# Will this change to a Trainium2 kernel pass its check?

The kernel runs 3 model parts in a row (gpt2xl, stablelm, starcoder3) on the 8 cores of one Trainium2 chip. It is written with Tile and Bass and kept as a source tree under src/, which a build step joins into one file. The check builds it, runs it in the instruction-level simulator with the race detector on, and compares the outputs with a reference. The source before the change passes.

## The change

~~~diff
--- a/src/common/gemm.py
+++ b/src/common/gemm.py
@@ -1,4 +1,4 @@
-def chain(m, s, out, bank, pairs, *ready, before=None):
+def chain(m, s, out, bank, pairs, *ready):
     m.pe.wait(*ready, *bank.freed)
     n = len(pairs)
     for k, (lhsT, rhs) in enumerate(pairs):
@@ -10,4 +10,16 @@
             seen.add(t.tensor.name)
             s.last(m.pe, t)
     return mark
+def twins(m, s, rows, cols, bank, pairs, *ready):
+    parts = [bank.f32[a:a + rows, 0:cols] for a in (0, 64)]
+    m.pe.wait(*ready, *bank.freed)
+    n = len(pairs)
+    for k, (lhsT, rhs) in enumerate(pairs):
+        inst = m.nc.tensor.matmul(parts[k % 2], lhsT, rhs, start=k < 2, stop=k >= n - 2, tile_position=(0, 64 * (k % 2)))
+    mark, seen = m.pe.tick(inst), set()
+    for t in (bank.f32, *(t for pair in pairs for t in pair)):
+        if t.tensor.name not in seen:
+            seen.add(t.tensor.name)
+            s.last(m.pe, t)
+    return parts, mark
 
--- a/src/gpt2xl/attention.py
+++ b/src/gpt2xl/attention.py
@@ -8,14 +8,18 @@
         odd, even = m.bank[6 + n % 2], m.bank[6 + (n + 1) % 2]
         if n + 1 < len(UNITS):
             half, slot = UNITS[n + 1]
-            maxes[n + 1] = scores.row_max(m, s, slot, half, m.bank[0:3], ())
+            maxes[n + 1] = scores.row_max(m, s, slot, half, m.bank[0:3], 0)
         if 0 <= n < len(UNITS):
             half, slot = UNITS[n]
             row = scores.max_row(m, s, slot, half, odd, (maxes[n],))
         if 0 <= n - 1 < len(UNITS):
             ph, ps = UNITS[n - 1]
             _, read[n - 1] = scores.mixed(m, s, ps, ph, m.PT[(n - 1) % 2], even, m.rinv[n % 2], probs[n - 1])
+        if n + 1 < len(UNITS) and UNITS[n + 1][0]:
+            half, slot = UNITS[n + 1]
+            maxes[n + 1] = scores.row_max(m, s, slot, half, m.bank[0:3], 1)
         if 0 <= n < len(UNITS):
+            half, slot = UNITS[n]
             probs[n] = scores.probabilities(m, s, slot, half, m.PT[n % 2], m.bank[3:6], row, (read.get(n - 2),))
 def run_a(m, state):
     with section(m, "attend_a") as s:
--- a/src/gpt2xl/front.py
+++ b/src/gpt2xl/front.py
@@ -2,7 +2,7 @@
 from src.common.lines import section
 from src.gpt2xl import config as c
 from src.gpt2xl import loads, norm1, pads, qkv, vectors
-ORDER = "S0 S1 C0 S2 T0 V0 C1 S3 T1 C2 S4 T2 V1 V2 C3 S5 T3 Q00 Q01 C4 T4 K00 K01 C5 T5 V3 V4 Q10 V5 Q11 K10 K11".split()
+ORDER = "S0 S1 C0 S2 T0 V0 C1 S3 T1 C2 S4 T2 V1 V2 C3 S5 T3 C4 Q00 T4 C5 Q01 T5 K00 K01 V3 V4 Q10 V5 Q11 K10 K11".split()
 def start(m):
     m.pid = m.nc.sync.partition_id()
     with section(m, "start") as s:
@@ -48,5 +48,5 @@
                 cols = cols or consts.turned(m, s, m.stage1b, m.cols1, 26, 4, bank, stage)
                 ready = [mark for i in range(3) for mark in turned[3 * b + i]]
                 wt, dst, bias = (m.wq, m.QT, 26) if step[0] == "Q" else (m.wk, m.KTr, 28)
-                qkv.heads(m, s, wt, dst, bias, b, int(step[2]), bank, w[step[0]], cols, *ready)
+                qkv.heads(m, s, wt, dst, bias, b, int(step[2]), bank, cols, w[step[0]], *ready)
 
--- a/src/gpt2xl/qkv.py
+++ b/src/gpt2xl/qkv.py
@@ -2,7 +2,7 @@
 from src.gpt2xl import config as c
 ACT = mybir.ActivationFunctionType
 ALU = mybir.AluOpType
-def heads(m, s, w, dst, bias, half, mt, bank, *ready):
+def heads(m, s, w, dst, bias, half, mt, bank, cols, *ready):
     nc = m.nc
     ps = bank.f32[:, 0:c.HALF]
     m.pe.wait(*ready, *bank.freed)
@@ -10,9 +10,9 @@
         inst = nc.tensor.matmul(ps, w[:, k, 128 * mt:128 * mt + 128], m.hT[half][:, k, :], start=k == 0, stop=k == c.KT - 1)
     mark = m.pe.tick(inst)
     col, t = m.cols1[:, bias + mt:bias + mt + 1], dst[half]
-    m.act.wait(mark, *ready)
+    m.act.wait(mark, cols)
     a = m.act.tick(nc.scalar.activation(t[0:64, 2 * mt, :], ps[0:64, :], ACT.Identity, bias=col[0:64, :]))
-    m.dve.wait(mark, *ready)
+    m.dve.wait(mark, cols)
     d = m.dve.tick(nc.vector.tensor_scalar(t[0:64, 2 * mt + 1, :], ps[64:128, :], col[64:128, :], None, ALU.add))
     bank.freed = (a, d)
     s.last(m.pe, w, bank.f32, m.hT[half])
--- a/src/gpt2xl/scores.py
+++ b/src/gpt2xl/scores.py
@@ -10,12 +10,11 @@
             out.append((i, 0, c.HALF, 0))
         out.append((i, half, 128 * (i + 1), half))
     return out
-def row_max(m, s, slot, half, banks, ready):
-    nc, used = m.nc, 0
-    for i, kh, n, col in pieces(half):
+def row_max(m, s, slot, half, banks, part):
+    nc, todo, mark = m.nc, pieces(half), None
+    for used, (i, kh, n, col) in list(enumerate(todo))[3 * part:3 * part + 3]:
         bank = banks[used % len(banks)]
-        used += 1
-        m.pe.wait(*ready, *bank.freed)
+        m.pe.wait(*bank.freed)
         last = kh == half
         inst = nc.tensor.matmul(bank.f32[:, 0:n], m.QT[half][:, slot, 128 * i:128 * i + 128], m.KTr[kh][:, slot, 0:n], start=True, stop=not last)
         if last:
@@ -26,7 +25,7 @@
         bank.freed = (mark,)
         s.last(m.pe, bank.f32, m.QT[half], m.KTr[kh], m.ident, m.mask_qk)
         s.last(m.dve, bank.f32, m.negm, m.mx)
-    if half:
+    if half and part:
         m.dve.wait(mark)
         mark = m.dve.tick(nc.vector.tensor_reduce(m.negm[:, slot, 3:6], m.mx, AX.X, ALU.max, negate=True))
         s.last(m.dve, m.negm, m.mx)
--- a/src/schedule.py
+++ b/src/schedule.py
@@ -1,3 +1,4 @@
+from concourse import mybir
 from src.common import consts, exchange, warm
 from src.common.lines import section
 from src.common.stream import tiled
@@ -91,8 +92,9 @@
     with section(m, "hidden_b") as s:
         names = ((m.w3[:, :, 0:384], "w_q"), (m.w3[:, :, 384:416], "w_k"), (m.w3[:, :, 416:448], "w_v"))
         weights(m, s, [(t, "starcoder3_" + name) for t, name in names])
-        m.stream.load(s, m.b3, [(m.b3[:, a:a + n], m.ins["starcoder3_" + name][None, :]) for a, name, n in ((0, "b_q", 384), (384, "b_k", 32), (416, "b_v", 32))])
-        m.stream.load(s, m.bo3, [(m.bo3, m.ins["starcoder3_b_o"][None, :])])
+        wide = lambda name: m.ins["starcoder3_" + name][None, :].partition_broadcast(24)
+        m.stream.load(s, m.b3w, [(m.b3w[:, a:a + n], wide(name)) for a, name, n in ((0, "b_q", 384), (384, "b_k", 32), (416, "b_v", 32))])
+        m.stream.load(s, m.bo3w, [(m.bo3w, wide("b_o"))])
         for f in range(3, c2.FT):
             hidden2.run(m, s, f, m.bank[4 + 2 * (f % 2):6 + 2 * (f % 2)])
         down2.pad(m, s)
@@ -105,6 +107,8 @@
         enter3.gather_parts(m, x, n)
     down2.scatter(m, x, 0)
     with section(m, "rows3") as s:
+        m.act.tick(m.nc.scalar.activation(m.warm, m.minus_half, mybir.ActivationFunctionType.Exp))
+        s.last(m.act, m.warm, m.minus_half)
         for n in range(2):
             down2.chunk(m, s, 1, n, m.bank[4 + n])
         mark = enter3.rows(m, s, m.bank[0:4])
@@ -117,34 +121,32 @@
 def starcoder3(m, x):
     ready = stablelm_down(m, x)
     with section(m, "project3") as s:
-        warm.keep(m, s, m.bank[7], 4)
         h3 = enter3.turn(m, s, ready, m.bank[0])
-        warm.keep(m, s, m.bank[7], 7)
+        warm.keep(m, s, m.bank[7], 6)
         project3.run(m, s, h3, m.bank[1])
+        output3.residual(m, s)
+        warm.keep(m, s, m.bank[7], 16)
     project3.scatter(m, x)
     down2.scatter(m, x, 1)
-    with section(m, "finish2") as s:
-        warm.keep(m, s, m.bank[7], 8)
-        down2.finish(m, s, m.bank[2:6])
-        warm.keep(m, s, m.bank[7], 12)
-    down2.send(m, x)
     with section(m, "attend3") as s:
         ready = rotary3.run(m, s, m.bank[0])
         past, new = m.bank[1:3], m.bank[3]
         views, marks = scores3.raw(m, s, ready, past, new)
-        m.sp.wait(marks[1])
         warm.keep(m, s, m.bank[7], 3)
         mark = scores3.minus_max(m, s, views, marks, new, past, m.bank[0])
         warm.keep(m, s, m.bank[7], 2)
         marks = scores3.exponentials(m, s, views, mark, new, past)
-        warm.keep(m, s, m.bank[7], 6)
+        warm.keep(m, s, m.bank[7], 3)
         values3.run(m, s, marks, m.bank[4], m.bank[5])
-        warm.keep(m, s, m.bank[7], 18)
-    down2.store(m)
     values3.gather(m, x)
+    with section(m, "finish2") as s:
+        down2.finish(m, s, m.bank[0:4])
+        warm.keep(m, s, m.bank[7], 7)
+    down2.send(m, x)
     with section(m, "output3") as s:
         output3.run(m, s, m.bank[6])
     output3.send(m, x)
+    down2.store(m)
 def phase(m, sems, outs, *stages):
     with exchange.opened(m, outs, sems) as cc:
         x = exchange.Phase(m, cc)
--- a/src/starcoder3/enter.py
+++ b/src/starcoder3/enter.py
@@ -30,6 +30,7 @@
 def centre(m, s, mark):
     mark = norm.scales(m, s, m.mv3, c.EPS, norm.aggregate(m, s, m.st3, m.mv3, 4, mark, again=2))
     ready = [norm.centred(m, s, line, m.xhat3[:, a:b], m.x3[:, a:b], m.mv3, mark) for line, a, b in ((m.dve, 0, 1280), (m.act, 1280, 2048))]
+    m.pool.wait(*ready)
     whole = m.pool.tick(m.nc.gpsimd.tensor_copy(m.x3[:, 2048:3072], m.x3[:, 0:1024]))
     s.last(m.pool, m.x3)
     m.stream.load(s, m.x3own, [(m.x3own, m.x3[:, bass.ds(m.pid * 384, 384)])], whole, reads=(m.x3,))
--- a/src/starcoder3/output.py
+++ b/src/starcoder3/output.py
@@ -8,12 +8,15 @@
         src = m.mixall.rearrange("p c (g t x) -> p g x c t", g=2, t=3)[:, g]
         marks.append(m.dve.tick(v.tensor_copy(m.mixc[:, 12 * g:12 * g + 12, :].rearrange("p x (c t) -> p x c t", c=8), src)))
     s.last(m.dve, m.mixall, m.mixc)
-    ps = bank.f32[0:24, 0:384]
-    pairs = [(m.mixc[:, h, :], m.wo3[:, h, :]) for h in range(24)] + [(m.ones[0:1, 0:24], m.bo3)]
-    m.dve.wait(gemm.chain(m, s, ps, bank, pairs, *marks))
-    mark = m.dve.tick(v.tensor_tensor(m.y3, ps, m.x3own, ALU.add))
+    (low, high), mark = gemm.twins(m, s, 24, 384, bank, [(m.mixc[:, h, :], m.wo3[:, h, :]) for h in range(24)], *marks)
+    m.dve.wait(mark)
+    m.dve.wait(m.dve.tick(v.tensor_tensor(m.y3f, low, m.x3b, ALU.add)))
+    mark = m.dve.tick(v.tensor_tensor(m.y3, high, m.y3f, ALU.add))
     bank.freed = (mark,)
-    s.last(m.dve, m.y3, m.x3own, bank.f32)
+    s.last(m.dve, m.y3, m.y3f, m.x3b, bank.f32)
+def residual(m, s):
+    m.pool.tick(m.nc.gpsimd.tensor_tensor(m.x3b, m.x3own, m.bo3w, ALU.add))
+    s.last(m.pool, m.x3b, m.x3own, m.bo3w)
 def send(m, x):
     x.gather(m.y2all, m.y3, "R t n -> S t (R n)")
     m.nc.sync.dma_start(m.outs[2], m.y2all)
--- a/src/starcoder3/plan.py
+++ b/src/starcoder3/plan.py
@@ -14,6 +14,8 @@
     m.xhat3 = p("xhat3", "D", 14336, [24, 2048])
     m.y3 = p("y3", "D", 0, [24, 384])
     m.x3own = p("x3own", "D", 1024, [24, 384])
+    m.x3b = p("x3b", "H", 0, [24, 384], F32)
+    m.y3f = p("y3f", "H", 1536, [24, 384], F32)
     m.mixc = p("mixc", "D", 18432, [128, 24, 24])
     m.h3T = p("h3T", "G", 8192, [128, c.KT, 24])
     m.q3 = p("q3", "B", 0, [24, 448], F32)
@@ -31,13 +33,13 @@
     m.snb = p("snb", "B", 7328, [3, 72])
     m.diag = p("diag", "B", 7488, [72, 72])
     m.neg72 = p("neg72", "B", 7648, [72, 1], F32)
-    m.bo3 = p("bo3", "B", 7680, [1, 384])
+    m.bo3w = p("bo3w", "B", 7680, [24, 384])
     m.P3 = p("P3", "G", 0, [128, c.NJ, c.NS])
     m.pnew = p("pnew", "G", 1600, [3, 72])
     m.mixT3 = p("mixT3", "G", 1792, [128, 72])
     m.rs = p("rs", "G", 1984, [128, 72], F32)
     m.mixall = p("mixall", "G", 2304, [128, 8, 72])
-    m.b3 = p("b3", "F", 17792, [1, 448])
+    m.b3w = p("b3w", "F", 17792, [24, 448])
     m.gained3 = p("gained3", "D", 4096, [128, c.KT, 24], F32)
     m.mv3 = p("mv3", "K", 2272, [24, 4], F32)
     m.cosb = p("cosb", "K", 3040, [72, 64])
--- a/src/starcoder3/project.py
+++ b/src/starcoder3/project.py
@@ -1,10 +1,14 @@
-from src.common import flip, gemm
+from concourse import mybir
+from src.common import gemm
 from src.starcoder3 import config as c
+ALU = mybir.AluOpType
 def run(m, s, ready, bank):
-    ps = bank.f32[0:24, 0:448]
-    pairs = [(m.h3T[:, k, :], m.w3[:, k, :]) for k in range(c.KT)] + [(m.ones[0:1, 0:24], m.b3)]
-    mark = gemm.chain(m, s, ps, bank, pairs, ready)
-    flip.copied(m, s, m.dve, m.q3, ps, mark, bank)
+    (low, high), mark = gemm.twins(m, s, 24, 448, bank, [(m.h3T[:, k, :], m.w3[:, k, :]) for k in range(c.KT)], ready)
+    m.dve.wait(mark)
+    m.dve.wait(m.dve.tick(m.nc.vector.tensor_tensor(m.q3, low, m.b3w, ALU.add)))
+    mark = m.dve.tick(m.nc.vector.tensor_tensor(m.q3, high, m.q3, ALU.add))
+    bank.freed = (mark,)
+    s.last(m.dve, m.q3, m.b3w, bank.f32)
 def scatter(m, x):
     x.scatter(m.q72, m.q3[:, 0:384].rearrange("t (h e) -> t h e", h=3), "R (S t) h e -> S (R t h) e")
     x.scatter(m.kn, m.q3[:, 384:416], "R (S t) n -> S t (R n)")
~~~

## Review

The diff splits row_max in src/gpt2xl/scores.py into two parts, and part 0 of a unit with half 1 now skips the closing reduce while max_row and mixed run in between. This look, taken from that hunk, asks which tiles row_max writes, what it returns, and which tiles max_row, mixed and probabilities read or overwrite.

~~~text
$ cat -n src/gpt2xl/scores.py | sed -n '1,80p'
1	from concourse import mybir
2	from src.gpt2xl import config as c
3	ACT = mybir.ActivationFunctionType
4	ALU = mybir.AluOpType
5	AX = mybir.AxisListType
6	def pieces(half):
7	    out = []
8	    for i in range(3):
9	        if half:
10	            out.append((i, 0, c.HALF, 0))
11	        out.append((i, half, 128 * (i + 1), half))
12	    return out
13	def row_max(m, s, slot, half, banks, ready):
14	    nc, used = m.nc, 0
15	    for i, kh, n, col in pieces(half):
16	        bank = banks[used % len(banks)]
17	        used += 1
18	        m.pe.wait(*ready, *bank.freed)
19	        last = kh == half
20	        inst = nc.tensor.matmul(bank.f32[:, 0:n], m.QT[half][:, slot, 128 * i:128 * i + 128], m.KTr[kh][:, slot, 0:n], start=True, stop=not last)
21	        if last:
22	            inst = nc.tensor.matmul(bank.f32[:, n - 128:n], m.ident, m.mask_qk, start=False, stop=True)
23	        m.dve.wait(m.pe.tick(inst))
24	        out = m.mx[:, i, col:col + 1] if half else m.negm[:, slot, i:i + 1]
25	        mark = m.dve.tick(nc.vector.tensor_reduce(out, bank.f32[:, 0:n], AX.X, ALU.max, negate=not half))
26	        bank.freed = (mark,)
27	        s.last(m.pe, bank.f32, m.QT[half], m.KTr[kh], m.ident, m.mask_qk)
28	        s.last(m.dve, bank.f32, m.negm, m.mx)
29	    if half:
30	        m.dve.wait(mark)
31	        mark = m.dve.tick(nc.vector.tensor_reduce(m.negm[:, slot, 3:6], m.mx, AX.X, ALU.max, negate=True))
32	        s.last(m.dve, m.negm, m.mx)
33	    return mark
34	def max_row(m, s, slot, half, bank, ready):
35	    nc = m.nc
36	    ps = bank.bf16[0:1, 512:896]
37	    m.pe.wait(*ready, *bank.freed)
38	    for i in range(3):
39	        col = 3 * half + i
40	        inst = nc.tensor.transpose(ps[:, 128 * i:128 * i + 128], m.negm[:, slot, col:col + 1], m.ident)
41	    m.act.wait(m.pe.tick(inst))
42	    mark = m.act.tick(nc.scalar.copy(m.QT[half][64:65, slot, :], ps))
43	    bank.freed = (mark,)
44	    s.last(m.pe, bank.f32, m.negm, m.ident)
45	    s.last(m.act, bank.f32, m.QT[half])
46	    return mark
47	def probabilities(m, s, slot, half, PT, banks, row, free):
48	    nc, used = m.nc, 0
49	    m.act.wait(*free)
50	    for j in range(3 * half + 3):
51	        bank = banks[used % len(banks)]
52	        used += 1
53	        d = j - 3 * half
54	        lo = max(0, d) * 128
55	        m.pe.wait(row, *bank.freed)
56	        inst = nc.tensor.matmul(bank.f32[:, lo:c.HALF], m.KTr[j // 3][:, slot, 128 * (j % 3):128 * (j % 3) + 128],
57	                                m.QT[half][:, slot, lo:c.HALF], start=True, stop=d < 0)
58	        if d >= 0:
59	            inst = nc.tensor.matmul(bank.f32[:, lo:lo + 128], m.ident, m.mask_kq, start=False, stop=True)
60	        m.act.wait(m.pe.tick(inst))
61	        mark = m.act.tick(nc.scalar.activation(PT[:, j, lo:c.HALF], bank.f32[:, lo:c.HALF], ACT.Exp, scale=0.125))
62	        bank.freed = (mark,)
63	        s.last(m.pe, bank.f32, m.KTr[j // 3], m.QT[half], m.ident, m.mask_kq)
64	        s.last(m.act, bank.f32, PT)
65	    return mark
66	def mixed(m, s, slot, half, PT, bank, rinv, ready):
67	    nc = m.nc
68	    ps = bank.f32[:, 0:195].rearrange("p (i e) -> p i e", i=3)
69	    m.pe.wait(ready, *bank.freed)
70	    for i in range(3):
71	        b = 3 * half + i
72	        for j in range(b + 1):
73	            inst = nc.tensor.matmul(ps[:, i, :], PT[:, j, 128 * i:128 * i + 128], m.V[:, j, slot, :], start=j == 0, stop=j == b)
74	    pe = m.pe.tick(inst)
75	    m.dve.wait(pe)
76	    m.dve.wait(m.dve.tick(nc.vector.reciprocal(rinv, ps[:, :, 64])))
77	    mark = m.dve.tick(nc.vector.tensor_tensor(m.mix[half][:, :, 64 * slot:64 * slot + 64], ps[:, :, 0:64],
78	                                              rinv.unsqueeze(2).to_broadcast([128, 3, 64]), ALU.mult))
79	    bank.freed = (mark,)
80	    s.last(m.pe, PT, m.V, bank.f32)
~~~

Lines 23-33 show that for half 1 row_max collects maxima in m.mx and reduces m.mx to m.negm at line 31; after the change mixed runs in between and writes rinv (line 76) and m.mix (line 77). Hazards so far: an overwrite of m.mx, row 64 of m.QT, the dropped waits in heads, and new tiles in starcoder3. From these names: where are mx, rinv, negm, mix, PT and QT placed?

~~~text
$ grep -rnE 'm\.(mx|rinv|negm|mix|PT|QT|KTr|V|cols1|hT|wq|wk) = |"(mx|rinv|negm|mix|PT|QT|KTr|hT)|mask_qk|UNITS' src
src/starcoder3/plan.py:17:    m.mixc = p("mixc", "D", 18432, [128, 24, 24])
src/starcoder3/plan.py:30:    m.mx3 = [p(f"mx3{i}", "B", 6848 + 160 * i, [128, 72]) for i in range(3)]
src/starcoder3/plan.py:37:    m.mixT3 = p("mixT3", "G", 1792, [128, 72])
src/starcoder3/plan.py:39:    m.mixall = p("mixall", "G", 2304, [128, 8, 72])
src/common/tables.py:5:    m.mask_qk = p("mask_qk", "K", 256, [128, 128])
src/common/tables.py:8:    m.cols1 = p("cols1", "K", 1024, [128, 64], F32)
src/common/consts.py:9:    g.memset(m.mask_qk, 0.0)
src/common/consts.py:10:    g.affine_select(m.mask_qk, m.mask_qk, [[-1, 128]], ALU.is_ge, NEVER, base=0, channel_multiplier=1)
src/gpt2xl/plan.py:5:    m.hT = [p(f"hT{h}", "D", h * 9984, [128, c.KT, c.HALF]) for h in range(2)]
src/gpt2xl/plan.py:11:    m.PT = [p(f"PT{i}", "F", 7680 + 4608 * i, [128, 6, c.HALF]) for i in range(2)]
src/gpt2xl/plan.py:12:    m.mix = [p(f"mix{h}", "F", 16896 + 1536 * h, [128, 3, 256]) for h in range(2)]
src/gpt2xl/plan.py:13:    m.mixown = p("mixown", "F", 0, [96, 8, 192])
src/gpt2xl/plan.py:14:    m.mix24 = p("mix24", "F", 3072, [96, 8, 64])
src/gpt2xl/plan.py:15:    m.mixT = p("mixT", "F", 4096, [128, c.KT, 96])
src/gpt2xl/plan.py:19:    m.QT = [p(f"QT{h}", "G", 3072 * h, [128, c.SLOTS, c.HALF]) for h in range(2)]
src/gpt2xl/plan.py:20:    m.KTr = [p(f"KTr{h}", "G", 6144 + 3072 * h, [128, c.SLOTS, c.HALF]) for h in range(2)]
src/gpt2xl/plan.py:21:    m.V = p("V", "G", 12288, [128, c.BLOCKS, c.SLOTS, 65])
src/gpt2xl/plan.py:38:    m.mx = p("mx", "K", 1760, [128, 3, 2], F32)
src/gpt2xl/plan.py:39:    m.negm = p("negm", "K", 2432, [128, c.SLOTS, c.BLOCKS])
src/gpt2xl/plan.py:40:    m.rinv = [p(f"rinv{i}", "K", at, [128, 3], F32) for i, at in enumerate((2496, 2240))]
src/gpt2xl/attention.py:4:UNITS = [(h, s) for h in range(2) for s in range(c.SLOTS)]
src/gpt2xl/attention.py:9:        if n + 1 < len(UNITS):
src/gpt2xl/attention.py:10:            half, slot = UNITS[n + 1]
src/gpt2xl/attention.py:12:        if 0 <= n < len(UNITS):
src/gpt2xl/attention.py:13:            half, slot = UNITS[n]
src/gpt2xl/attention.py:15:        if 0 <= n - 1 < len(UNITS):
src/gpt2xl/attention.py:16:            ph, ps = UNITS[n - 1]
src/gpt2xl/attention.py:18:        if 0 <= n < len(UNITS):
src/gpt2xl/attention.py:25:        steps(m, s, 5, len(UNITS) + 1, state)
src/gpt2xl/scores.py:22:            inst = nc.tensor.matmul(bank.f32[:, n - 128:n], m.ident, m.mask_qk, start=False, stop=True)
src/gpt2xl/scores.py:27:        s.last(m.pe, bank.f32, m.QT[half], m.KTr[kh], m.ident, m.mask_qk)
~~~

The grep places mx at region K byte 1760 (24 bytes), negm at 2432, rinv at 2496 and 2240, each pairwise apart, so mixed itself does not overwrite mx through rinv. Following src/gpt2xl/plan.py:38, this look asks which other gpt2xl tiles lie in regions B, F, G and K, and which of them also hold bytes 1760 to 1784 of K.

~~~text
$ cat -n src/gpt2xl/plan.py | sed -n '1,60p'
1	from src.common.arena import F32
2	from src.gpt2xl import config as c
3	def place(m):
4	    p = m.arena.place
5	    m.hT = [p(f"hT{h}", "D", h * 9984, [128, c.KT, c.HALF]) for h in range(2)]
6	    m.h2T = [p(f"h2T{h}", "D", h * 9984, [128, 8, c.KT, 48]) for h in range(2)]
7	    m.recv = [p(f"recv{b}", "D", b * 3200, [128, c.D]) for b in range(c.BLOCKS)]
8	    m.wq, m.wk, m.wv = (p(f"w{n}", "E", 6656 * i, [128, c.KT, 256]) for i, n in enumerate("qkv"))
9	    m.xt = [p(f"xt{b}", "A", 3200 * b, [128, c.D]) for b in range(c.BLOCKS)]
10	    m.xhat = [p(f"centred{i}", "F", 3072 + 3200 * i, [128, c.D]) for i in range(3)]
11	    m.PT = [p(f"PT{i}", "F", 7680 + 4608 * i, [128, 6, c.HALF]) for i in range(2)]
12	    m.mix = [p(f"mix{h}", "F", 16896 + 1536 * h, [128, 3, 256]) for h in range(2)]
13	    m.mixown = p("mixown", "F", 0, [96, 8, 192])
14	    m.mix24 = p("mix24", "F", 3072, [96, 8, 64])
15	    m.mixT = p("mixT", "F", 4096, [128, c.KT, 96])
16	    m.xhat2 = p("xhat2", "F", 7680, [96, c.D])
17	    m.h2own = p("h2own", "F", 10880, [128, 2, c.KT, 48])
18	    m.part = [p(f"part{b}", "F", 3200 * b, [128, c.D]) for b in range(c.BLOCKS)]
19	    m.QT = [p(f"QT{h}", "G", 3072 * h, [128, c.SLOTS, c.HALF]) for h in range(2)]
20	    m.KTr = [p(f"KTr{h}", "G", 6144 + 3072 * h, [128, c.SLOTS, c.HALF]) for h in range(2)]
21	    m.V = p("V", "G", 12288, [128, c.BLOCKS, c.SLOTS, 65])
22	    m.hid = [p(f"hid{h}", "G", 5376 * h, [128, c.FT, c.HALF]) for h in range(2)]
23	    m.y0 = p("y0own", "G", 10752, [96, c.D])
24	    m.xres = p("xres", "H", 0, [96, c.D], F32)
25	    m.wo = p("wo", "A", 0, [128, c.KT, c.D])
26	    m.wup = p("wup", "B", 0, [128, c.KT, c.FF])
27	    m.wdn = p("wdn", "B", 20800, [128, 6, c.D])
28	    m.wdn6 = p("wdn6", "B", 40000, [128, 400])
29	    m.wup6 = p("wup6", "F", 13408, [128, c.KT, 128])
30	    m.xown = p("xown", "D", 0, [96, c.D])
31	    m.rowb = p("rowb", "D", 3200, [96, c.D])
32	    m.rowd = p("rowd", "G", 10752, [96, c.D])
33	    m.stage1 = p("stage1", "H", 0, [26, 128])
34	    m.stage1b = p("stage1b", "H", 256, [4, 128])
35	    m.stage1c = p("stage1c", "H", 512, [33, 128])
36	    m.st = [p(f"st{i}", "K", at, [128, 4, 6], F32) for i, at in enumerate((2304, 2112))]
37	    m.mv = [p(f"mv{i}", "K", at, [128, 4], F32) for i, at in enumerate((2400, 2208))]
38	    m.mx = p("mx", "K", 1760, [128, 3, 2], F32)
39	    m.negm = p("negm", "K", 2432, [128, c.SLOTS, c.BLOCKS])
40	    m.rinv = [p(f"rinv{i}", "K", at, [128, 3], F32) for i, at in enumerate((2496, 2240))]
41	    m.bv = p("bv", "K", 2528, [128, 256])
~~~

The unit placements of mx, rinv and negm are known from the earlier grep; the diff also adds x3b and y3f in region H, bo3w in B and b3w in F with 24 rows instead of 1. From those names in src/starcoder3/plan.py: which tiles anywhere in src lie in regions H, K and B or in F above byte 16000?

~~~text
$ grep -rnE 'p\(f?"[A-Za-z0-9_{}]+", "(H|K|B)"|p\(f?"[A-Za-z0-9_{}]+", "F"|p = |def p\(|def place|def tile' src
src/main.py:18:def tile_stack_gpt2xl_stablelm_starcoder3_kernel(tc, ins, outs):
src/starcoder3/plan.py:3:def place(m):
src/starcoder3/plan.py:4:    p = m.arena.place
src/starcoder3/plan.py:8:    m.y0odd = p("y0odd", "B", 16896, [64, 1600])
src/starcoder3/plan.py:9:    m.w3 = p("w3", "B", 20800, [128, c.KT, 448])
src/starcoder3/plan.py:19:    m.q3 = p("q3", "B", 0, [24, 448], F32)
src/starcoder3/plan.py:20:    m.q72 = p("q72", "B", 1792, [72, 128], F32)
src/starcoder3/plan.py:21:    m.kn = p("kn", "B", 2304, [3, 256], F32)
src/starcoder3/plan.py:22:    m.vn = p("vn", "B", 3328, [3, 256], F32)
src/starcoder3/plan.py:23:    m.vnb = p("vnb", "B", 4352, [3, 256])
src/starcoder3/plan.py:24:    m.turn = [p(f"turn{i}", "B", 4864 + 512 * i, [72, 128], F32) for i in range(2)]
src/starcoder3/plan.py:26:    m.qr = p("qr", "B", 5888, [72, 128])
src/starcoder3/plan.py:27:    m.kr = p("kr", "B", 6144, [3, 256])
src/starcoder3/plan.py:28:    m.qT3 = p("qT3", "B", 6656, [128, 72])
src/starcoder3/plan.py:29:    m.kT3 = p("kT3", "B", 6816, [128, 2, 3])
src/starcoder3/plan.py:30:    m.mx3 = [p(f"mx3{i}", "B", 6848 + 160 * i, [128, 72]) for i in range(3)]
src/starcoder3/plan.py:31:    m.snb = p("snb", "B", 7328, [3, 72])
src/starcoder3/plan.py:32:    m.diag = p("diag", "B", 7488, [72, 72])
src/starcoder3/plan.py:33:    m.neg72 = p("neg72", "B", 7648, [72, 1], F32)
src/starcoder3/plan.py:34:    m.bo3 = p("bo3", "B", 7680, [1, 384])
src/starcoder3/plan.py:40:    m.b3 = p("b3", "F", 17792, [1, 448])
src/starcoder3/plan.py:42:    m.mv3 = p("mv3", "K", 2272, [24, 4], F32)
src/starcoder3/plan.py:43:    m.cosb = p("cosb", "K", 3040, [72, 64])
src/starcoder3/plan.py:44:    m.sinb = p("sinb", "K", 3168, [72, 64])
src/starcoder3/plan.py:45:    m.ss = p("ss", "K", 3296, [72, 2, 64], F32)
src/starcoder3/plan.py:46:    m.st3 = p("st3", "K", 1952, [24, 6, 6], F32)
src/starcoder3/plan.py:47:    m.pick8 = p("pick8", "K", 3808, [64, 24])
src/starcoder3/plan.py:48:    m.mask3 = p("mask3", "K", 3872, [3, 2, 3, 12])
src/starcoder3/rotary.py:22:    tp = bank.bf16
src/common/arena.py:28:    def place(self, name, zone, at, shape, dtype=BF16):
src/common/lines.py:4:        self.name, self.e, self.sem, self.step = name, engine, m.tc.alloc_semaphore("line_" + name), step
src/common/lines.py:46:    m.pe, m.act, m.dve, m.pool, m.sp = (
src/common/stream.py:18:def tiled(dst, src):
src/common/tables.py:2:def place(m):
src/common/tables.py:3:    p = m.arena.place
src/common/tables.py:4:    m.ident = p("ident", "K", 0, [128, 128])
src/common/tables.py:5:    m.mask_qk = p("mask_qk", "K", 256, [128, 128])
src/common/tables.py:6:    m.mask_kq = p("mask_kq", "K", 512, [128, 128])
src/common/tables.py:7:    m.ones = p("ones", "K", 768, [128, 128])
src/common/tables.py:8:    m.cols1 = p("cols1", "K", 1024, [128, 64], F32)
(84 lines in all)
~~~

The gpt2xl page shows K 1760 named by mx, with st, mv, negm, rinv and bv from 2112 upward; the wider grep was cut at 40 lines, so region H is not fully listed. It pointed to src/common/lines.py:4, where a line allocates its semaphore. This look, following section and s.last in the diff, asks how tick, wait and last count and order engines.

~~~text
$ cat -n src/common/lines.py | sed -n '1,75p'
1	from contextlib import contextmanager
2	class Line:
3	    def __init__(self, m, name, engine, step=1):
4	        self.name, self.e, self.sem, self.step = name, engine, m.tc.alloc_semaphore("line_" + name), step
5	        self.n, self.seen, self.part = 0, {}, None
6	    def tick(self, inst):
7	        inst.then_inc(self.sem, self.step)
8	        self.n += self.step
9	        return self, self.n, self.part
10	    def wait(self, *marks):
11	        for mark in marks:
12	            if mark is None or mark[2] != self.part or self.seen.get(mark[0].name, 0) >= mark[1]:
13	                continue
14	            self.seen[mark[0].name] = mark[1]
15	            self.e.wait_ge(mark[0].sem, mark[1])
16	    def mark(self):
17	        return self, self.n, self.part
18	    def settle(self):
19	        self.wait(self.mark())
20	class Section:
21	    def __init__(self, m, serial):
22	        self.m, self.ends, self.serial = m, {}, serial
23	    def last(self, line, *tensors):
24	        for t in tensors:
25	            name = t.tensor.name
26	            self.ends.setdefault(name, [self.m.arena.whole[name], {}])[1][line.name] = (line, line.n)
27	    def fill(self, done):
28	        for t, by in self.ends.values():
29	            for line, n in by.values():
30	                done.setdefault((line.sem, n), []).append(t)
31	        for line in self.m.lines:
32	            if line.n:
33	                done.setdefault((line.sem, line.n), [])
34	@contextmanager
35	def section(m, name):
36	    done, s = {}, Section(m, m.sections)
37	    m.sections += 1
38	    for line in m.lines:
39	        line.n, line.seen, line.part = 0, {}, s.serial
40	    with m.tc.tile_critical(name=name, done=done):
41	        yield s
42	        s.fill(done)
43	def make(m):
44	    nc = m.nc
45	    m.sections = 0
46	    m.pe, m.act, m.dve, m.pool, m.sp = (
47	        Line(m, n, e) for n, e in (("pe", nc.tensor), ("act", nc.scalar), ("dve", nc.vector), ("pool", nc.gpsimd), ("sp", nc.sync)))
48	    m.lines = [m.pe, m.act, m.dve, m.pool, m.sp]
~~~

lines.py answered: wait skips a count already seen, counts restart per section, it adds no wait of an engine for its own tick unless the code asks for one, as row_max line 30 does. Open hazard: the DVE reduce of unit n+1 reading m.mx, then part 0 of the next unit overwriting it, with mixed no longer between. From that: do docs order same-engine overwrites?

~~~text
$ grep -rnE 'same[- ]engine|program order|in[- ]order|write[- ]after[- ]read|WAR\b|pipelin' docs
(library or docs, not printed)
~~~

It pointed to docs/trainium-docs/engines/02-vector-engine.md lines 313-325, the last of which treats a read after a write on one engine; overwrites after a read were not settled by those lines. The detector decides the m.mx hazard. This look asks where lib defines the race detector and how it treats two accesses of one engine.

~~~text
$ grep -rnE '[Rr]ace_?[Dd]etect|detect_races|RaceDetector|same.engine|relaxed_order|write.after.read|\bWAR\b' lib/concourse
(library or docs, not printed)
~~~

It pointed to lib/concourse/race_detector.pyi from line 2 to the class at line 112. Those hits did not show how one engine's accesses are ordered. This look, taken there, asks whether an engine's own earlier read counts as finished when its next instruction writes, which decides the DVE overwrite of m.mx by part 0 of the next unit.

~~~text
$ cat -n lib/concourse/race_detector.pyi | sed -n '1,80p'
(library or docs, not printed)
~~~

The stub's first 80 lines describe PSUM bank conflicts and race classes but did not show how an engine's own read against its next write is treated. The m.mx overwrite is therefore still open. Which lines of docs speak of races, overwrites or reads of one engine without a semaphore?

~~~text
$ grep -rnE 'RaceCondition|race detector|race_detector|overwrit.{0,60}(engine|read)|(same|own|one) engine.{0,80}(wait|semaphore|order|race)|anti-dep|relaxed ordering' docs
(library or docs, not printed)
~~~

It pointed to docs/trainium-docs/engines/02-vector-engine.md lines 325-354, on consecutive DVE operations without a semaphore and on held Vector instructions. Which pairs of DVE accesses to one address, read then write included, does the page say need a wait? That decides the m.mx overwrite between line 31 and line 25.

~~~text
$ cat -n docs/trainium-docs/engines/02-vector-engine.md | sed -n '311,358p'
(library or docs, not printed)
~~~

Those lines did not settle an overwrite after a read; line 30 waits before the reduce reads m.mx, so it orders that read after the writes, not the later overwrite after the read. Still open from the diff: the removed before parameter, tile_position, m.warm, and region H under x3b and y3f. Which lines use or place these?

~~~text
$ grep -rnE ', "H",|before|tile_position|m\.(warm|minus_half|x3own|bo3|b3)\b' src
src/starcoder3/output.py:12:    pairs = [(m.mixc[:, h, :], m.wo3[:, h, :]) for h in range(24)] + [(m.ones[0:1, 0:24], m.bo3)]
src/starcoder3/output.py:14:    mark = m.dve.tick(v.tensor_tensor(m.y3, ps, m.x3own, ALU.add))
src/starcoder3/output.py:16:    s.last(m.dve, m.y3, m.x3own, bank.f32)
src/starcoder3/project.py:5:    pairs = [(m.h3T[:, k, :], m.w3[:, k, :]) for k in range(c.KT)] + [(m.ones[0:1, 0:24], m.b3)]
src/starcoder3/plan.py:16:    m.x3own = p("x3own", "D", 1024, [24, 384])
src/starcoder3/plan.py:34:    m.bo3 = p("bo3", "B", 7680, [1, 384])
src/starcoder3/plan.py:40:    m.b3 = p("b3", "F", 17792, [1, 448])
src/starcoder3/enter.py:35:    m.stream.load(s, m.x3own, [(m.x3own, m.x3[:, bass.ds(m.pid * 384, 384)])], whole, reads=(m.x3,))
src/schedule.py:61:def block(m, x, b, banks, before=None):
src/schedule.py:63:        if before:
src/schedule.py:64:            before(s)
src/schedule.py:94:        m.stream.load(s, m.b3, [(m.b3[:, a:a + n], m.ins["starcoder3_" + name][None, :]) for a, name, n in ((0, "b_q", 384), (384, "b_k", 32), (416, "b_v", 32))])
src/schedule.py:95:        m.stream.load(s, m.bo3, [(m.bo3, m.ins["starcoder3_b_o"][None, :])])
src/common/norm.py:22:    m.pool.wait(m.pool.tick(g.tensor_tensor(mv[:, 2:3], mv[:, 1:2], m.minus_half[lo:lo + n, :], ALU.pow)))
src/common/norm.py:24:    s.last(m.pool, mv, m.minus_half)
src/common/gemm.py:1:def chain(m, s, out, bank, pairs, *ready, before=None):
src/common/tables.py:11:    m.minus_half = p("minus_half", "K", 1792, [128, 1], F32)
src/common/tables.py:13:    m.warm = p("warm", "K", 2304, [128, 1], F32)
src/common/tables.py:14:    m.stage2 = p("stage2", "H", 768, [80, 128])
src/common/consts.py:14:    g.memset(m.minus_half, -0.5)
src/common/consts.py:16:    m.nc.scalar.activation(m.warm, m.minus_half, mybir.ActivationFunctionType.Exp)
src/gpt2xl/down.py:13:                                                tile_position=(32 * n, 0))))
src/gpt2xl/plan.py:24:    m.xres = p("xres", "H", 0, [96, c.D], F32)
src/gpt2xl/plan.py:33:    m.stage1 = p("stage1", "H", 0, [26, 128])
src/gpt2xl/plan.py:34:    m.stage1b = p("stage1b", "H", 256, [4, 128])
src/gpt2xl/plan.py:35:    m.stage1c = p("stage1c", "H", 512, [33, 128])
~~~

The parameter before was named in gemm.py only on line 1, minus_half lies at K 1792 beyond mx, and xres (H 0) and st (K 2304) share bytes with new uses: x3b, y3f and m.warm. From src/common/arena.py:28, the place method: how are overlapping tiles separated?

~~~text
$ cat -n src/common/arena.py | sed -n '1,60p'
1	from concourse import mybir
2	BF16, F32 = mybir.dt.bfloat16, mybir.dt.float32
3	P = 128
4	SLAB = 212_800
5	ZONE = dict(
6	    A=0,
7	    B=41_600,
8	    C=84_800,
9	    D=129_856,
10	    E=149_824,
11	    F=166_720,
12	    G=186_688,
13	    H=202_112,
14	    K=208_512,
15	)
16	class Bank:
17	    def __init__(self, nc, n):
18	        self.f32 = nc.alloc_psum_tensor(f"bank{n}", [P, 512], F32)[:]
19	        self.bf16 = self.f32.bitcast(BF16)
20	        self.freed = ()
21	class Arena:
22	    def __init__(self, nc):
23	        self.nc = nc
24	        self.base = (nc.sbuf_base + 31) // 32 * 32
25	        self.slab = nc.alloc_sbuf_tensor("slab", [P, SLAB], mybir.dt.uint8)
26	        self.bank = [Bank(nc, n) for n in range(8)]
27	        self.whole = {b.f32.tensor.name: b.f32 for b in self.bank}
28	    def place(self, name, zone, at, shape, dtype=BF16):
29	        size = 4 if dtype == F32 else 2
30	        for n in shape[1:]:
31	            size *= n
32	        start = ZONE[zone] + at
33	        assert start % 32 == 0 and start + size <= SLAB, (name, start, size)
34	        t = self.nc.alloc_sbuf_tensor_at(name, list(shape), dtype, offset=self.base + start)[:]
35	        self.whole[t.tensor.name] = t
36	        return t
~~~

arena.py lines 28-36 place tiles at fixed addresses, so arena.py holds no tile slots to wait on; what separates tiles sharing bytes was not shown there. The mx overwrite weighs most: no DVE self-wait stands between line 31 and the next part 0. The printed pages do not settle how the detector treats it, so it stays open. Does the changed kernel pass the check?

## Verdict

1. The change splits row_max for half 1: part 0, then max_row and mixed, then part 1 with the closing reduce of m.mx (scores.py line 31). gpt2xl/plan.py line 38 gives one mx; rinv (line 40) has two buffers.
2. Before, mixed stood between that reduce and the next unit's first write of mx (line 25). Line 76 makes DVE wait for its own reciprocal tick, hence for the earlier reduce.
3. Now part 1's reduce is followed on DVE directly by the next part 0. Line 30 waits before the reduce, not after it. The first write waits only for PE (line 23), and PE waits for bank.freed (line 18), a piece's tick older than the reduce. lines.py lines 6-15 add no implicit wait. Reading mx and overwriting mx[:, 0, 0] thus have only engine order.
4. Closed: mx, negm and rinv share no bytes (plan.py lines 38-40); the reduce's read after its writes is covered by line 30; before appears in gemm.py only on line 1.
5. Open: x3b and y3f over xres in H, m.warm over st at K 2304, the twins matmuls, the dropped waits in heads, and the front order.
6. No printed line settles whether engine order is enough for an overwrite after a read, so step 3 is not proven. The alternating rinv suggests that the detector likely wants a semaphore. Likely outcome: a data race on mx.

Forecast: data race.

## The check

~~~text
tile_stack_gpt2xl_stablelm_starcoder3.py: 43 modules, 1458 lines
E   concourse.bass_interp.WorkerRaceCondition: Worker process crashed during simulation: 1 (exit code 1), 2 (exit code 1), 3 (exit code 1), 4 (exit code 1), 5 (exit code 1), 6 (exit code 1), 7 (exit code 1), 8 (exit code 1)
E   Worker 1 raised bass_rust.RaceCondition: Single-core race (core 0)
E   WRITE(timed_kernel/mx_166) without proper synchronization with prior op READ(timed_kernel/mx_166) which is DVE instruction #115, but this WRITE is only synchronized with DVE instructions through #114.
E   Prior Instruction I-1206 : DVE TensorReduce wait:S[line_dve]>=84 out=[dt.bfloat16@timed_kernel/negm_167_set+3:[[24, 128], [1, 3]]] in=[dt.float32@timed_kernel/mx_166_set:[[6, 128], [2, 3], [1, 2]]] op=AluOpType.max axis=AxisListType.X negate=True  update:S[line_dve]++1 layer=timed_kernel
E   Current Instruction I-1223 : DVE TensorReduce wait:S[line_pe]>=72 out=[dt.float32@timed_kernel/mx_166_set:[[6, 128], [1, 1]]] in=[dt.float32@bank0_set:[[512, 128], [1, 384]]] op=AluOpType.max axis=AxisListType.X negate=False  update:S[line_dve]++1 layer=timed_kernel
E   Prior READ AP: PhysicalAccessPattern(ap=[[6, 128], [2, 3], [1, 2]], offset=0, dtype=dt.float32, dynamic_ap_info=None, memref='timed_kernel/mx_166', memsetref='timed_kernel/mx_166_set', shape_register=None, bass_ap=None)
E   Current WRITE AP: PhysicalAccessPattern(ap=[[6, 128], [1, 1]], offset=0, dtype=dt.float32, dynamic_ap_info=None, memref='timed_kernel/mx_166', memsetref='timed_kernel/mx_166_set', shape_register=None, bass_ap=None)
E   Shadow view of prior READ:598
E   Shadow view of current WRITE:576
E   Prior Instruction Traceback:
E     File "test_sim_stack_gpt2xl_stablelm_starcoder3.py", line 1161, in test_tile_stack_gpt2xl_stablelm_starcoder3
E       _rtest()
E     File "test_sim_stack_gpt2xl_stablelm_starcoder3.py", line 867, in test_tile_stack_gpt2xl_stablelm_starcoder3
E       _ret = tile_stack_gpt2xl_stablelm_starcoder3_kernel(tc, ins, outs)
E     File "src/main.py:30, in tile_stack_gpt2xl_stablelm_starcoder3_kernel
E       schedule__run(m)
E     File "src/schedule.py:159, in schedule__run
E       schedule__phase(m, 8, [m.mixown, m.mix24, *m.h2T], schedule__gpt2xl_middle)
E     File "src/schedule.py:154, in schedule__phase
E       stage(m, x)
E     File "src/schedule.py:44, in schedule__gpt2xl_middle
E       gpt2xl_attention__run_a(m, state)
E     File "src/gpt2xl/attention.py:26, in gpt2xl_attention__run_a
E       gpt2xl_attention__steps(m, s, -1, 5, state)
E     File "src/gpt2xl/attention.py:20, in gpt2xl_attention__steps
E       maxes[n + 1] = gpt2xl_scores__row_max(m, s, slot, half, m.bank[0:3], 1)
E     File "src/gpt2xl/scores.py:30, in gpt2xl_scores__row_max
E       mark = m.dve.tick(nc.vector.tensor_reduce(m.negm[:, slot, 3:6], m.mx, gpt2xl_scores__AX.X, gpt2xl_scores__ALU.max, negate=True))
E   Current Instruction Traceback:
E     File "test_sim_stack_gpt2xl_stablelm_starcoder3.py", line 1161, in test_tile_stack_gpt2xl_stablelm_starcoder3
E       _rtest()
E     File "test_sim_stack_gpt2xl_stablelm_starcoder3.py", line 867, in test_tile_stack_gpt2xl_stablelm_starcoder3
E       _ret = tile_stack_gpt2xl_stablelm_starcoder3_kernel(tc, ins, outs)
E     File "src/main.py:30, in tile_stack_gpt2xl_stablelm_starcoder3_kernel
E       schedule__run(m)
E     File "src/schedule.py:159, in schedule__run
E       schedule__phase(m, 8, [m.mixown, m.mix24, *m.h2T], schedule__gpt2xl_middle)
E     File "src/schedule.py:154, in schedule__phase
E       stage(m, x)
E     File "src/schedule.py:44, in schedule__gpt2xl_middle
...
E     File "src/gpt2xl/scores.py:24, in gpt2xl_scores__row_max
E       mark = m.dve.tick(nc.vector.tensor_reduce(out, bank.f32[:, 0:n], gpt2xl_scores__AX.X, gpt2xl_scores__ALU.max, negate=not half))
E   caused by RuntimeError: in instruction I-1223: OpDebugInfo(OpDebugInfoData { op_name: None, tensorizer_id: None, filename: Some("tile_stack_gpt2xl_stablelm_starcoder3.py"), lineno: Some(235), bass_funcname: Some("gpt2xl_scores__row_max"), kernel_name: Some("test_tile_stack_gpt2xl_stablelm_starcoder3:timed_kernel"), 
E   (The other workers' errors are in this exception's `raised`, and on stderr.)
1 failed
~~~

## Finding the cause

The check answered with a data race: DVE instruction 115, the closing reduce, reads mx and the next row_max overwrites it while synchronized only through 114. The printed row_max has no wait for DVE's own latest tick ahead of its first piece, and settle in lines.py line 18 makes a line wait for its own latest tick. Does a settle before part 0 cure this, and does another error follow?

The message names I-1206, the DVE reduce at changed scores.py line 30 that reads mx into negm[:, slot, 3:6], and I-1223, the DVE reduce at line 24 that writes the first column of mx for the next unit. The change moved the closing reduce into part 1, which runs after mixed. Before, mixed stood between the closing reduce and the next row_max, and its wait on the reciprocal tick proved the reduce finished. Now DVE goes from the part 1 reduce to the next part 0 with only a wait on PE (line_pe 72). PE waits for bank.freed, which is older than the reduce, and DVE's own wait before the reduce (line_dve 84) reaches the tick of the last piece, so DVE is known finished only through instruction 114, while the reduce is 115. The hunk in attention.py that calls row_max twice set it off.

~~~diff
--- a/src/gpt2xl/scores.py
+++ b/src/gpt2xl/scores.py
@@ -12,6 +12,8 @@
     return out
 def row_max(m, s, slot, half, banks, part):
     nc, todo, mark = m.nc, pieces(half), None
+    if half and not part:
+        m.dve.settle()
     for used, (i, kh, n, col) in list(enumerate(todo))[3 * part:3 * part + 3]:
         bank = banks[used % len(banks)]
         m.pe.wait(*bank.freed)
~~~

With settle, DVE waits for its own latest tick, the closing reduce included, before part 0 overwrites mx, so this race should be gone. The split around mixed stays. The hunks in starcoder3 have not been reached by a run and could likely still show an error; a pass is the likelier result.

~~~text
tile_stack_gpt2xl_stablelm_starcoder3.py: 43 modules, 1460 lines
Relative error of output 0 in the simulator: 3.959e-03
Relative error of output 1 in the simulator: 5.571e-03
Relative error of output 2 in the simulator: 6.178e-03
1 passed
~~~

## Why

The change splits row_max in src/gpt2xl/scores.py and puts the closing reduce of m.mx after mixed. Before, mixed stood between that reduce and the next row_max, and DVE waited there for its reciprocal tick, which follows the reduce. Now the next part 0 overwrites m.mx after a wait on line_pe alone, and PE's bank mark is older than the reduce. The failing run names the pair: I-1206 reads mx as DVE instruction 115, I-1223 writes it synchronized only through 114. Adding m.dve.settle() before part 0 for half 1, with the rest kept, made the check pass.

Within a section, the overwrite of mx after its closing reduce held where DVE waited in between for its own tick at or after the reduce, and raced where it waited only for a PE tick resting on older DVE ticks.

Read before the verdict: src/gpt2xl/scores.py:1-80, src/gpt2xl/plan.py:1-60, src/common/lines.py:1-75, lib/concourse/race_detector.pyi:1-80, docs/trainium-docs/engines/02-vector-engine.md:311-358, src/common/arena.py:1-60.
